# Will this change to a Trainium2 kernel pass its check?

The kernel runs 3 model parts in a row (tinystar, lstm, stablelm) on the 8 cores of one Trainium2 chip. It is written with Tile and Bass and kept as a source tree under src/, which a build step joins into one file. The check builds it, runs it in the instruction-level simulator with the race detector on, and compares the outputs with a reference. The source before the change passes.

## The change

~~~diff
--- a/src/common/stream.py
+++ b/src/common/stream.py
@@ -1,11 +1,28 @@
+import math
 from src.common.order import SYNC
 RING, DEPTH = 3, 3
 class Stream:
     def __init__(self, env):
-        self.env, self.count, self.gate = env, 0, None
+        self.env, self.count, self.gate, self.queue = env, 0, None, []
         self.ring = [[env.tc.alloc_semaphore(f"stream{i}_{j}") for j in range(DEPTH)] for i in range(RING)]
     def hold(self, inst):
         self.gate = inst
+    def later(self, loads):
+        self.queue.append(loads)
+    def pump(self, megabytes, after=None):
+        if after is not None:
+            self.hold(after)
+        while self.queue and megabytes > 0:
+            load = next(self.queue[0], None)
+            if load is None:
+                self.queue.pop(0)
+                continue
+            megabytes -= sum(math.prod(part.shape) for part, _, _ in load[1]) * 2e-6
+            self.issue([load])
+    def need(self, tiles, count):
+        while len(tiles) < count:
+            assert self.queue, "a load is missing from the queue"
+            self.pump(0.1)
     def issue(self, loads):
         for tile, parts in loads:
             pieces = [piece for part in parts for piece in cut(*part)]
--- a/src/lstm/layer.py
+++ b/src/lstm/layer.py
@@ -1,7 +1,7 @@
 from src.common.types import BF16, P
 from src.lstm import config as c
 from src.lstm.load import Weights, first_state
-from src.lstm.output import Slices, WholeBlock
+from src.lstm.output import Slices
 from src.lstm.step import Gates, advance
 class Lstm:
     def __init__(self, env, ins):
@@ -41,8 +41,6 @@
     def finish(self, i, gates):
         state = advance(self.env, gates, self.cell)
         self.env.exchange.gather(self.trail[:, :, i * c.SEQS : (i + 1) * c.SEQS], state[:])
-    def whole(self, j, banks):
-        return WholeBlock(self.env, self.w, j, banks)
     def slice_loads(self):
         self.slices = Slices(self.env, self.w)
         return self.slices.loads(self.ins, self.x)
--- a/src/lstm/load.py
+++ b/src/lstm/load.py
@@ -17,16 +17,11 @@
             out=self.pick[:], in_=self.pick[:], pattern=[[-1, 4], [0, c.PAIR]], compare_op=ALU.is_equal,
             fill=0.0, base=0, channel_multiplier=1,
         )
-        self.rows = arena.tile("l.rows", [1, c.HIDDEN], BF16)
-        nc.gpsimd.dma_start(out=self.rows[:], in_=self.ins["lstm_b_o"].rearrange("(n p) -> n p", n=1))
     def gate_loads(self):
         self.w_back = self.env.arena.tile("l.wback", [P, c.KB, 4, P], BF16)
         self.w_in = self.env.arena.tile("l.win", [P, c.KB, 4, P], BF16)
         for t, name in ((self.w_back, "lstm_w_back"), (self.w_in, "lstm_w_in")):
             yield t, [(t[:, :, i, :], blocks(self.ins[name][:, self.gate_cols(gate)]), 1) for i, gate in enumerate(c.GATES)]
-    def out_loads(self):
-        self.w_o = self.env.arena.tile("l.wo", [P, c.KB, c.HIDDEN], BF16)
-        yield self.w_o, [(self.w_o[:], blocks(self.ins["lstm_w_o"]), 8)]
 def first_state(env, ins):
     nc, arena, eye = env.nc, env.arena, env.consts.ident[0 : c.SEQS, 0 : c.SEQS]
     raw = arena.tile("l.h0raw", [c.SEQS, c.HIDDEN], BF16)
--- a/src/lstm/output.py
+++ b/src/lstm/output.py
@@ -1,36 +1,14 @@
 from src.common.stream import blocks
 from src.common.types import BF16, F32, P
 from src.lstm import config as c
-def add_x(env, out, x, j, k, source=None):
+def add_x(env, out, x, j):
     for n in range(2):
         half, slot = divmod(c.SKIP + 2 * j + n, c.SLOTS)
-        src = source[:, half, slot, :] if source is not None else x[half][:, slot, k % c.X_BLOCKS, :]
         rows = slice(n * c.CHUNK, (n + 1) * c.CHUNK)
-        env.nc.tensor.matmul(out[rows], lhsT=src, rhs=env.consts.ident[:], start=False, stop=True, skip_group_check=True)
-class WholeBlock:
-    def __init__(self, env, w, j, banks):
-        self.env, self.w, self.j = env, w, j
-        self.acc = [env.arena.bank(b, [P, 512], F32, "rows") for b in banks]
-    def residual(self, x):
-        for half, acc in enumerate(self.acc):
-            cols = slice(half * 512, (half + 1) * 512)
-            self.env.nc.tensor.matmul(acc[:], lhsT=self.env.consts.ones[0:1, :], rhs=self.w.rows[0:1, cols], start=True, stop=True)
-            for k in range(4):
-                add_x(self.env, acc[:, k * P : (k + 1) * P], x, self.j, 4 * half + k)
-    def trail(self, half, blocks, trail):
-        cols = slice(half * 512, (half + 1) * 512)
-        for k in blocks:
-            rows = trail[:, k, self.j * P : (self.j + 1) * P]
-            self.env.nc.tensor.matmul(self.acc[half][:], lhsT=rows, rhs=self.w.w_o[:, k, cols], start=False, stop=True, skip_group_check=True)
-    def store(self, half, out):
-        cols = slice(half * 512, (half + 1) * 512)
-        if half:
-            self.env.nc.scalar.copy(out[:, cols], self.acc[half][:])
-        else:
-            self.env.nc.vector.tensor_copy(out[:, cols], self.acc[half][:])
+        env.nc.tensor.matmul(out[rows], lhsT=x[:, half, slot, :], rhs=env.consts.ident[:], start=False, stop=True, skip_group_check=True)
 class Slices:
     def __init__(self, env, w):
-        self.env, self.w = env, w
+        self.env, self.w, self.there = env, w, []
     def loads(self, ins, x):
         env, at = self.env, self.env.ds(self.env.pid * P, P)
         self.w_o = env.arena.tile("l.wos", [P, c.KB, P], BF16)
@@ -39,12 +17,14 @@
         yield self.row, [(self.row[:], ins["lstm_b_o"][at].rearrange("(n p) -> n p", n=1), 1)]
         self.x = env.arena.tile("l.slice", [P, 2, c.SLOTS, c.CHUNK], BF16)
         mine = [half[:, :, env.ds(env.pid % c.X_BLOCKS, 1), :].rearrange("p r one t -> p r (one t)") for half in x]
+        self.there.append(self.x)
         yield self.x, [(self.x[:, i], src, 1) for i, src in enumerate(mine)]
     def block(self, j, trail, bank):
         env, nc = self.env, self.env.nc
+        env.stream.need(self.there, 1)
         acc = env.arena.bank(bank, [P, P], F32, "slice")
         nc.tensor.matmul(acc[:], lhsT=env.consts.ones[0:1, :], rhs=self.row[:], start=True, stop=True)
-        add_x(env, acc[:], None, j, 0, source=self.x)
+        add_x(env, acc[:], self.x, j)
         for k in range(c.KB):
             rows = trail[:, k, j * P : (j + 1) * P]
             nc.tensor.matmul(acc[:], lhsT=rows, rhs=self.w_o[:, k, :], start=False, stop=True, skip_group_check=True)
--- a/src/lstm/plan.py
+++ b/src/lstm/plan.py
@@ -5,8 +5,6 @@
     return [
         Region("l.win", c.KB * 512 * 2, "t1.att", "values"),
         Region("l.wback", c.KB * 512 * 2, "t1.att", "values"),
-        Region("l.wo", c.KB * c.HIDDEN * 2, "t1.att", "early"),
-        Region("l.rows", c.HIDDEN * 2, "begin", "early"),
         Region("l.gates", 128 * 2, "begin", "values"),
         Region("l.pick", 4 * c.PAIR * 2, "begin", "values"),
         Region("l.h0raw", c.HIDDEN * 2, "begin", "begin"),
@@ -17,9 +15,10 @@
         Region("l.x0", x, "t1.up", "early"),
         Region("l.x1", x, "t1.up", "values"),
         Region("l.trail", c.KB * c.ROWS * 2, "t1.up", "end"),
-        Region("l.slice", 2 * c.SLOTS * c.CHUNK * 2, "early", "end"),
+        Region("l.slice", 2 * c.SLOTS * c.CHUNK * 2, "hand", "end"),
+        Region("l.mine", 128 * 2, "hand", "early"),
         Region("l.part", 5 * 128 * 2, "values", "end"),
-        Region("l.wos", c.KB * 128 * 2, "early", "end"),
+        Region("l.wos", c.KB * 128 * 2, "hand", "end"),
         Region("l.bos", 128 * 2, "begin", "end"),
     ]
 
--- a/src/lstm/step.py
+++ b/src/lstm/step.py
@@ -26,7 +26,7 @@
         cols = slice((i % 2) * c.SEQS, (i % 2 + 1) * c.SEQS)
         for g in range(4):
             for k in range(c.KB):
-                self.add(self.acc[g // 2][:, g % 2, cols], self.w.w_back[:, k, g, :], state(k))
+                self.last = self.add(self.acc[g // 2][:, g % 2, cols], self.w.w_back[:, k, g, :], state(k))
         return [acc[:, :, cols] for acc in self.acc]
 def advance(env, gates, cell):
     nc = env.nc
--- a/src/schedule.py
+++ b/src/schedule.py
@@ -1,4 +1,5 @@
 from contextlib import ExitStack
+from itertools import islice
 from src.common import consts
 from src.common.arena import Arena
 from src.common.env import Env
@@ -15,6 +16,7 @@
 from src.tinystar import plan as tinystar_plan
 from src.tinystar.layer import TinyStar
 STAGES = ["begin", "t0.att", "t0.up", "t0.down", "t1.att", "t1.up", "t1.down", "hand", "early", "qkv", "scores", "values", "end"]
+WINDOW = 1.1
 STATE = 5.9
 def regions():
     return consts.regions() + tinystar_plan.regions() + lstm_plan.regions() + stablelm_plan.regions()
@@ -43,14 +45,15 @@
     stable.begin()
     stream.issue(w[1].up_loads())
     tiny.mlp_up(0)
-    stream.issue(w[1].down_loads())
+    down = w[1].down_loads()
+    stream.issue(islice(down, 3))
     tiny.mlp_down(0)
     stream.hold(tiny.project(1))
+    stream.issue(down)
     stream.issue(lstm.w.gate_loads())
-    stream.issue(lstm.w.out_loads())
     stream.issue(stable.keys.loads("t1.att"))
     tiny.attend(1)
-    env.exchange.open(lstm.shared() + stable.shared() + homes, 15)
+    env.exchange.open(lstm.shared() + stable.shared() + homes, 16)
     stream.issue(stable.keys.loads("t1.up"))
     tiny.mlp_up(1)
     stream.issue(stable.keys.loads("t1.down"))
@@ -59,32 +62,27 @@
     nc, rows = env.nc, tiny.result()
     weave = Weave(env, 7)
     part = env.arena.tile("l.part", [P, 5, P], BF16)
-    def store_x(x):
-        nc.scalar.dma_start(out=outs[1][0:P, :], in_=x[:, 0:1024])
     def recurrence():
         lstm.open_pair(0)
         gates = lstm.recur(0)
         nc.scalar.preload_act_table_set("exp_and_others")
         yield 3.0
         yield Wait(6.5)
-        env.stream.hold(lstm.drive(steps=1, first=0))
-        for loads in (stable.keys.loads("hand"), stable.w.qkv_loads(), lstm.slice_loads()):
-            env.stream.issue(loads)
+        here = lstm.drive(steps=1, first=0)
+        env.stream.pump(WINDOW, after=here)
         lstm.finish(0, gates)
         yield 2.5
         lstm.drive(steps=1, first=1)
         yield 2.5
         yield Wait(3.4)
         for i in range(1, lstm_config.STEPS):
-            lstm.finish(i, lstm.recur(i))
+            gates = lstm.recur(i)
+            env.stream.pump(WINDOW if i + 1 < lstm_config.STEPS else 1e9, after=lstm.gates.last)
+            lstm.finish(i, gates)
             yield 1.8
             wait = STATE
             if i == 1:
-                nc.scalar.dma_start(out=y0[:, 0, :], in_=rows[:])
-                env.exchange.to_first(y0, rows[:])
-                block = lstm.whole(0, (4, 5))
-                block.residual(lstm.x)
-                weave.add(1, stablelm(block), STATE)
+                weave.add(1, stablelm(), STATE)
             if i == 6:
                 weave.add(2, others(), STATE + 1.5)
             if i % 2 and i + 1 < lstm_config.STEPS:
@@ -94,23 +92,34 @@
                 wait -= 3.2
             yield Wait(wait)
         yield from row_slices(env, lstm, part, y1, range(5, 6))
-    def stablelm(block):
-        yield from stable.start(block, store_x, lstm.trail)
+    def stablelm():
+        mine = env.arena.tile("l.mine", [P, P], BF16)
+        nc.vector.tensor_copy(mine[:], lstm.slice_block(0, 4)[:])
+        env.exchange.gather(stable.x[:].rearrange("b (r n) -> b r n", r=8), mine[:])
+        yield 1.0
+        yield Wait(5.5)
+        nc.scalar.dma_start(out=outs[1][0:P, :], in_=stable.x[:])
+        yield from stable.start()
         for _ in keys:
             pass
         yield from stable.attention()
         yield from stable.finish(outs[2])
     def others():
+        nc.scalar.dma_start(out=y0[:, 0, :], in_=rows[:])
+        env.exchange.to_first(y0, rows[:])
         yield from row_slices(env, lstm, part, y1, range(1, 5))
         store_tokens(env, y0, outs[0])
         store_rows(env, y1, outs[1], 1, 5)
     with by_hand(env.tc):
         lstm.take(rows)
         stable.open()
+        for loads in (stable.keys.loads("hand"), stable.w.qkv_loads(), lstm.slice_loads(), stable.value_loads("hand")):
+            env.stream.later(loads)
         keys = stable.keys.turn()
         weave.add(0, recurrence())
         weave.add(3, keys)
         weave.run()
+        env.stream.pump(1e9)
         store_rows(env, y1, outs[1], 5, 6)
 def row_slices(env, lstm, part, home, blocks):
     for j in blocks:
--- a/src/stablelm/config.py
+++ b/src/stablelm/config.py
@@ -9,6 +9,6 @@
 RES = 4
 PIECES = 16
 PER = SEQS // PIECES
-KEYS_BY = (("t1.att", 3), ("t1.up", 7), ("t1.down", 12), ("hand", 16))
-VALUES_BY = (("qkv", 3), ("scores", 14), ("values", 16))
+KEYS_BY = (("t1.att", 6), ("t1.up", 9), ("t1.down", 12), ("hand", 16))
+VALUES_BY = (("hand", 4), ("scores", 14), ("values", 16))
 
--- a/src/stablelm/layer.py
+++ b/src/stablelm/layer.py
@@ -10,35 +10,28 @@
         self.keys, self.values = Keys(env, ins["stablelm_k_past"]), []
     def shared(self):
         self.all = self.env.arena.tile("s.all", [P, 8, 2, c.SEQS], BF16)
-        return [self.all[:], self.ys]
+        self.x = self.env.arena.tile("s.x", [P, c.HALF], BF16)
+        return [self.all[:], self.ys, self.x[:]]
     def begin(self):
         self.w.biases()
     def open(self):
         self.qz = self.env.arena.tile("s.qz", [P, c.HEADS, 2, c.SEQS], BF16)
         self.env.nc.gpsimd.memset(self.qz[:], 0.0)
-    def start(self, block, store_x, trail):
-        env, nc, w = self.env, self.env.nc, self.w
-        x = env.arena.tile("s.x", [P, c.WIDTH], BF16)
-        for half in range(2):
-            for k in range(0, 8, 4):
-                block.trail(half, range(k, k + 4), trail)
-                yield 1.1
-            block.store(half, x)
-        store_x(x)
-        env.stream.issue(self.value_loads("qkv"))
-        nc.gpsimd.tensor_copy(x[:, c.HALF :], x[:, 0 : c.HALF])
+    def start(self):
+        env, nc, w, x = self.env, self.env.nc, self.w, self.x
         self.res = env.arena.tile("s.res", [P, c.SHARD], BF16)
-        nc.scalar.dma_start(out=self.res[:], in_=x[:, env.ds(env.pid * c.SHARD, c.SHARD)])
+        nc.scalar.dma_start(out=self.res[:], in_=x[:, env.ds(env.pid % 4 * c.SHARD, c.SHARD)])
         hat = qkv.norm_rows(env, x)
         yield Wait(5.0)
         h = qkv.norm_turned(env, w, hat)
         yield 0.5
         yield Wait(2.4)
+        env.stream.need(w.qkv, 4)
         qk, self.val = yield from qkv.project(env, w, h)
         qkv.rotate(env, w, qk)
         dup = qkv.double_queries(env, qk)
         self.snew = qkv.new_scores(env, qk)
-        env.stream.issue(self.value_loads("scores"))
+        env.stream.later(self.value_loads("scores"))
         yield Wait(2.4)
         qkv.turn_queries(env, dup, self.qz)
         yield 0.4
@@ -48,8 +41,8 @@
         sc = yield from attend.scores(env, self.qz, self.keys.pieces)
         pz = env.arena.tile("s.pz", [P, 2, c.HEADS, 2, c.SEQS], BF16)
         nc.gpsimd.memset(pz[:], 0.0)
-        env.stream.issue(self.value_loads("values"))
-        env.stream.issue(w.out_loads())
+        env.stream.later(self.value_loads("values"))
+        env.stream.later(w.out_loads())
         yield Wait(0.8)
         s = attend.turn_scores(env, sc)
         yield 1.1
@@ -59,15 +52,17 @@
         half = attend.new_values(env, pnew, self.val)
         yield 1.6
         yield Wait(1.4)
+        env.stream.need(self.values, c.PIECES)
         accs = yield from attend.products(env, self.values, pz)
         mix = attend.combine(env, accs, half)
         env.exchange.gather(self.all[:].rearrange("p r k b -> p r (k b)"), mix[:].rearrange("p k b -> p (k b)"))
         yield Wait(7.5)
     def finish(self, out):
         env, nc = self.env, self.env.nc
+        env.stream.need(self.w.o, 1)
         acc = env.arena.bank(5, [P, c.SHARD], F32, "y")
         for k in range(c.KB):
-            nc.tensor.matmul(acc[:], lhsT=self.all[:, k // 2, k % 2, :], rhs=self.w.o[:, k, :], start=k == 0, stop=k == c.KB - 1)
+            nc.tensor.matmul(acc[:], lhsT=self.all[:, k // 2, k % 2, :], rhs=self.w.o[0][:, k, :], start=k == 0, stop=k == c.KB - 1)
         y = env.arena.tile("s.y", [P, c.SHARD], BF16)
         nc.vector.tensor_add(y[:], acc[:], self.res[:])
         yield 2.5
--- a/src/stablelm/load.py
+++ b/src/stablelm/load.py
@@ -3,7 +3,7 @@
 from src.stablelm import config as c
 class Weights:
     def __init__(self, env, ins):
-        self.env, self.ins = env, ins
+        self.env, self.ins, self.qkv, self.o = env, ins, [], []
     def biases(self):
         nc, arena, ins = self.env.nc, self.env.arena, self.ins
         self.rows = arena.tile("s.rows", [1, 3, c.SHARD], BF16)
@@ -24,11 +24,15 @@
         self.turn = arena.tile("s.turn", [P, 2, c.TURN], F32)
         nc.vector.tensor_copy(self.turn[:], spread[:])
     def qkv_loads(self):
-        self.qkv = self.env.arena.tile("s.wqkv", [P, c.KB, 3, c.SHARD], BF16)
-        yield self.qkv, [(self.qkv[:, :, i, :], blocks(self.ins[f"stablelm_w_{n}"]), 4) for i, n in enumerate("qkv")]
+        for q in range(4):
+            t = self.env.arena.tile(f"s.wqkv{q}", [P, c.KB // 4, 3, c.SHARD], BF16)
+            rows = slice(q * c.WIDTH // 4, (q + 1) * c.WIDTH // 4)
+            self.qkv.append(t)
+            yield t, [(t[:, :, i, :], blocks(self.ins[f"stablelm_w_{n}"][rows]), 1) for i, n in enumerate("qkv")]
     def out_loads(self):
-        self.o = self.env.arena.tile("s.wo", [P, c.KB, c.SHARD], BF16)
-        yield self.o, [(self.o[:], blocks(self.ins["stablelm_w_o"]), 4)]
+        t = self.env.arena.tile("s.wo", [P, c.KB, c.SHARD], BF16)
+        self.o.append(t)
+        yield t, [(t[:], blocks(self.ins["stablelm_w_o"]), 4)]
 def cache_piece(env, past, name, i):
     tile = env.arena.tile(name, [P, c.PER, 256], BF16)
     rows = past[i * c.PER : (i + 1) * c.PER].rearrange("b h s e -> b (h s e)").rearrange("b (p f) -> p b f", p=P)
@@ -46,6 +50,7 @@
     def turn(self):
         env, nc, turns = self.env, self.env.nc, 0
         for i in range(c.PIECES):
+            env.stream.need(self.pieces, i + 1)
             for n in range(0, c.PER, 4):
                 turned = env.arena.bank(self.BANKS[turns % 2], [P, 4, 256], BF16, "kt")
                 part = self.pieces[i][:, n : n + 4, :]
--- a/src/stablelm/plan.py
+++ b/src/stablelm/plan.py
@@ -3,13 +3,12 @@
 def regions():
     piece = c.PER * 256 * 2
     out = [
-        Region("s.wqkv", c.KB * 3 * c.SHARD * 2, "hand", "qkv"),
         Region("s.wo", c.KB * c.SHARD * 2, "values", "end"),
         Region("s.rows", 3 * c.SHARD * 2, "begin", "qkv"),
         Region("s.stack", 128 * 2, "begin", "begin"),
         Region("s.cols", 32 * 4, "begin", "qkv"),
         Region("s.turn", 2 * c.TURN * 4, "begin", "qkv"),
-        Region("s.x", c.WIDTH * 2, "early", "end"),
+        Region("s.x", c.HALF * 2, "t1.up", "end"),
         Region("s.hat", c.HALF * 2, "qkv", "qkv"),
         Region("s.h", c.KB * c.SEQS * 2, "qkv", "qkv"),
         Region("s.qk", 2 * c.SHARD * 4, "qkv", "qkv"),
@@ -31,6 +30,7 @@
         Region("s.y", c.SHARD * 2, "values", "end"),
         Region("s.res", c.SHARD * 2, "qkv", "end"),
     ]
+    out += [Region(f"s.wqkv{q}", c.KB // 4 * 3 * c.SHARD * 2, "hand", "qkv") for q in range(4)]
     since = lambda table, i: next(stage for stage, n in table if i < n)
     out += [Region(f"s.k{i}", piece, since(c.KEYS_BY, i), "scores") for i in range(c.PIECES)]
     out += [Region(f"s.v{i}", piece, since(c.VALUES_BY, i), "values") for i in range(c.PIECES)]
--- a/src/stablelm/qkv.py
+++ b/src/stablelm/qkv.py
@@ -25,7 +25,7 @@
         acc = arena.bank(bank, [P, n, c.SHARD], F32, "qkv")
         nc.tensor.matmul(acc[:], lhsT=env.consts.ones[0:1, :], rhs=w.rows[:, part, :], start=True, stop=False)
         for k in range(c.KB):
-            nc.tensor.matmul(acc[:], lhsT=h[:, k, :], rhs=w.qkv[:, k, part, :], start=False, stop=k == c.KB - 1)
+            nc.tensor.matmul(acc[:], lhsT=h[:, k, :], rhs=w.qkv[k // 4][:, k % 4, part, :], start=False, stop=k == c.KB - 1)
             if k % 4 == 3:
                 yield 0.55 * n
         flat = acc[:].rearrange("b i n -> b (i n)")
~~~

## Review

The change replaces the WholeBlock path with a slice block and a gather into s.x, and puts later loads into a queue. What does src/schedule.py show of the order of stages, streams, exchanges and weave threads before the change?

~~~text
$ cat -n src/schedule.py | sed -n '1,80p'
1	from contextlib import ExitStack
2	from src.common import consts
3	from src.common.arena import Arena
4	from src.common.env import Env
5	from src.common.exchange import Exchange
6	from src.common.order import by_hand
7	from src.common.stream import Stream
8	from src.common.types import BF16, P
9	from src.common.weave import Wait, Weave
10	from src.lstm import config as lstm_config
11	from src.lstm import plan as lstm_plan
12	from src.lstm.layer import Lstm
13	from src.stablelm import plan as stablelm_plan
14	from src.stablelm.layer import StableLm
15	from src.tinystar import plan as tinystar_plan
16	from src.tinystar.layer import TinyStar
17	STAGES = ["begin", "t0.att", "t0.up", "t0.down", "t1.att", "t1.up", "t1.down", "hand", "early", "qkv", "scores", "values", "end"]
18	STATE = 5.9
19	def regions():
20	    return consts.regions() + tinystar_plan.regions() + lstm_plan.regions() + stablelm_plan.regions()
21	def run(tc, ins, outs):
22	    with ExitStack() as stack:
23	        env = Env(tc, stack, Arena(tc, stack, regions(), STAGES))
24	        env.consts = consts.Consts(env.arena)
25	        env.stream = Stream(env)
26	        tiny, lstm, stable = TinyStar(env, ins), Lstm(env, ins), StableLm(env, ins)
27	        y0 = tc.nc.dram_tensor("y0_rows", [P, 8, 768], BF16)[:, :, :]
28	        y1 = tc.nc.dram_tensor("y1_parts", [P, 8, 5 * P], BF16)[:, :, :]
29	        env.exchange = Exchange(env)
30	        env.exchange.open(tiny.shared(), 2)
31	        tokens(env, tiny, lstm, stable, ins, [y0, y1])
32	        steps(env, tiny, lstm, stable, y0, y1, outs)
33	        env.exchange.close()
34	def tokens(env, tiny, lstm, stable, ins, homes):
35	    w, stream = tiny.w, env.stream
36	    tiny.begin(ins)
37	    stream.issue(w[0].query_loads())
38	    stream.hold(tiny.project(0))
39	    for loads in (w[0].out_loads, w[0].up_loads, w[0].down_loads, w[1].query_loads, w[1].out_loads):
40	        stream.issue(loads())
41	    tiny.attend(0)
42	    lstm.begin()
43	    stable.begin()
44	    stream.issue(w[1].up_loads())
45	    tiny.mlp_up(0)
46	    stream.issue(w[1].down_loads())
47	    tiny.mlp_down(0)
48	    stream.hold(tiny.project(1))
49	    stream.issue(lstm.w.gate_loads())
50	    stream.issue(lstm.w.out_loads())
51	    stream.issue(stable.keys.loads("t1.att"))
52	    tiny.attend(1)
53	    env.exchange.open(lstm.shared() + stable.shared() + homes, 15)
54	    stream.issue(stable.keys.loads("t1.up"))
55	    tiny.mlp_up(1)
56	    stream.issue(stable.keys.loads("t1.down"))
57	    tiny.mlp_down(1)
58	def steps(env, tiny, lstm, stable, y0, y1, outs):
59	    nc, rows = env.nc, tiny.result()
60	    weave = Weave(env, 7)
61	    part = env.arena.tile("l.part", [P, 5, P], BF16)
62	    def store_x(x):
63	        nc.scalar.dma_start(out=outs[1][0:P, :], in_=x[:, 0:1024])
64	    def recurrence():
65	        lstm.open_pair(0)
66	        gates = lstm.recur(0)
67	        nc.scalar.preload_act_table_set("exp_and_others")
68	        yield 3.0
69	        yield Wait(6.5)
70	        env.stream.hold(lstm.drive(steps=1, first=0))
71	        for loads in (stable.keys.loads("hand"), stable.w.qkv_loads(), lstm.slice_loads()):
72	            env.stream.issue(loads)
73	        lstm.finish(0, gates)
74	        yield 2.5
75	        lstm.drive(steps=1, first=1)
76	        yield 2.5
77	        yield Wait(3.4)
78	        for i in range(1, lstm_config.STEPS):
79	            lstm.finish(i, lstm.recur(i))
80	            yield 1.8
~~~

The lines show the old recurrence thread up to the first lines of its step loop. The hazards are SBUF regions placed by stage and lost write-after-read waits on late loads. How does the arena place regions?

~~~text
$ cat -n src/common/arena.py | sed -n '1,56p'
1	import random
2	from dataclasses import dataclass
3	from src.common.types import BANK_BYTES
4	SBUF_BYTES = 186 * 1024
5	ALIGN = 64
6	TRIES = 20000
7	@dataclass(frozen=True)
8	class Region:
9	    name: str
10	    bytes: int
11	    first: str
12	    last: str
13	def first_fit(order):
14	    placed, where = [], {}
15	    for name, size, first, last in order:
16	        offset = 0
17	        for lo, hi in sorted((o, o + s) for o, s, b, e in placed if b <= last and first <= e):
18	            if offset + size <= lo:
19	                break
20	            offset = max(offset, hi)
21	        placed.append((offset, size, first, last))
22	        where[name] = offset
23	    return where, max(o + s for o, s, _, _ in placed)
24	def layout(regions, stages, limit):
25	    at = {s: n for n, s in enumerate(stages)}
26	    order = [(r.name, -(-r.bytes // ALIGN) * ALIGN, at[r.first], at[r.last]) for r in regions]
27	    assert len({r[0] for r in order}) == len(order), "arena: a region is listed twice"
28	    order.sort(key=lambda r: (-r[3], r[2], -r[1]))
29	    where, high = first_fit(order)
30	    rand = random.Random(0)
31	    for _ in range(TRIES):
32	        if high <= limit:
33	            return where
34	        other = order[:]
35	        other.insert(rand.randrange(len(other)), other.pop(rand.randrange(len(other))))
36	        there, top = first_fit(other)
37	        if top <= high:
38	            order, where, high = other, there, top
39	    raise ValueError(f"arena: the plan needs {high} bytes, {limit} are there")
40	class Arena:
41	    def __init__(self, tc, stack, regions, stages):
42	        self.tc, self.nc = tc, tc.nc
43	        self.regions = {r.name: r for r in regions}
44	        self.where = layout(regions, stages, SBUF_BYTES)
45	        self.sbuf = stack.enter_context(tc.sbuf_pool(name="arena", bufs=1))
46	        self.psum = stack.enter_context(tc.psum_pool(name="banks", bufs=1))
47	    def tile(self, name, shape, dtype):
48	        size = dtype_bytes(dtype)
49	        for n in shape[1:]:
50	            size *= n
51	        assert size <= self.regions[name].bytes, f"{name}: {size} bytes asked, {self.regions[name].bytes} planned"
52	        return self.sbuf.tile(list(shape), dtype, name=name.replace(".", "_"), tag=name, offset=self.where[name])
53	    def bank(self, first, shape, dtype, name="acc"):
54	        return self.psum.tile(list(shape), dtype, name=f"{name}_b{first}", tag=f"bank{first}", offset=first * BANK_BYTES)
55	def dtype_bytes(dtype):
56	    return {"bfloat16": 2, "float32": 4, "int32": 4, "uint32": 4}[str(dtype).split(".")[-1]]
~~~

src/schedule.py imports by_hand from src/common/order.py. What do by_hand and SYNC do to the scheduler's order?

~~~text
$ cat -n src/common/order.py | sed -n '1,12p'
1	from concourse import mybir
2	from src.common.types import BANK_F32, F32, P
3	SYNC = mybir.DependencyInfo(mybir.DependencyClass.Sync, mybir.DependencyReason.DATA)
4	HAND = {mybir.EngineType.PE, mybir.EngineType.Activation, mybir.EngineType.DVE}
5	def by_hand(tc, engines=HAND):
6	    return tc.manual_schedule(engines=engines)
7	def after(tc, later, earlier, why):
8	    tc.add_manual_dep(later.ins, earlier.ins.name, SYNC, reason=why)
9	def keep_warm(env, bank, count):
10	    scratch = env.arena.bank(bank, [P, BANK_F32], F32, "warm")
11	    for _ in range(count):
12	        env.nc.tensor.matmul(scratch[:], lhsT=env.consts.ident[:], rhs=env.consts.wide[:], start=True, stop=True)
~~~

src/schedule.py imports Wait and Weave from src/common/weave.py. In what order does the weave run its threads?

~~~text
$ cat -n src/common/weave.py | sed -n '1,36p'
1	from dataclasses import dataclass
2	from src.common.order import keep_warm
3	WARM_US, WARM_MOST = 0.3, 12
4	@dataclass(frozen=True)
5	class Wait:
6	    us: float
7	@dataclass
8	class Lane:
9	    chain: object
10	    rank: int
11	    ready: float
12	class Weave:
13	    def __init__(self, env, warm_bank):
14	        self.env, self.warm_bank, self.now, self.lanes = env, warm_bank, 0.0, []
15	    def add(self, rank, chain, after=0.0):
16	        self.lanes.append(Lane(chain, rank, self.now + after))
17	        self.lanes.sort(key=lambda lane: lane.rank)
18	    def run(self):
19	        while self.lanes:
20	            lane = next((lane for lane in self.lanes if lane.ready <= self.now + 1e-6), None)
21	            if lane is None:
22	                self.idle(min(lane.ready for lane in self.lanes))
23	                continue
24	            cost = next(lane.chain, None)
25	            if cost is None:
26	                self.lanes.remove(lane)
27	            elif isinstance(cost, Wait):
28	                lane.ready = self.now + cost.us
29	            else:
30	                self.now += cost
31	                lane.ready = self.now
32	    def idle(self, until):
33	        count = int((until - self.now) / WARM_US) - 1
34	        if count > 0:
35	            keep_warm(self.env, self.warm_bank, min(count, WARM_MOST))
36	        self.now = until
~~~

The files show a first-fit arena by stage and the weave lanes. New hazard: the rows store moves from i == 1 to others() at i == 6. Until which stage does the rows region live?

~~~text
$ cat -n src/tinystar/plan.py | sed -n '1,40p'
1	from src.common.arena import Region
2	from src.tinystar import config as c
3	def regions():
4	    out = [
5	        Region("t.x", c.WIDTH * 4, "begin", "t1.down"),
6	        Region("t.xin", c.WIDTH * 2, "begin", "t0.att"),
7	        Region("t.hat", c.WIDTH * 2, "begin", "t1.up"),
8	        Region("t.h", c.WIDTH * 2, "begin", "t1.up"),
9	        Region("t.q", c.HEADS * 128 * 2, "begin", "t1.att"),
10	        Region("t.own", 2 * 128 * 2, "begin", "t1.att"),
11	        Region("t.v", 10 * 128 * 2, "begin", "t1.att"),
12	        Region("t.mix", c.WIDTH * 2, "begin", "t1.att"),
13	        Region("t.hid", c.HIDDEN * 2, "t0.up", "t1.down"),
14	        Region("t.which", 16 * 64 * 4, "begin", "begin"),
15	        Region("t.inv0", 2048, "begin", "t1.att"),
16	        Region("t.inv1", 2048, "begin", "t1.att"),
17	        Region("t.tri", 2 * 64 * 2, "begin", "t1.att"),
18	        Region("t.kv", 8 * 128 * 2, "begin", "t1.att"),
19	        Region("t.raw0", 8 * 256 * 2, "begin", "t0.att"),
20	        Region("t.raw1", 8 * 256 * 2, "begin", "t1.att"),
21	        Region("t.rows", c.LAYERS * c.WIDTH * 2, "begin", "t1.down"),
22	        Region("t.cols0", 128 * 4, "begin", "t1.down"),
23	        Region("t.cols1", 128 * 4, "begin", "t1.down"),
24	        Region("t.stack0", 128 * 2, "begin", "begin"),
25	        Region("t.stack1", 128 * 2, "begin", "begin"),
26	        Region("t.out", c.WIDTH * 2, "hand", "early"),
27	    ]
28	    out += [Region(f"t.p{i}", 1024, "begin", "t1.att") for i in range(6)]
29	    att = [("begin", "t0.att"), ("begin", "t1.att")]
30	    up = [("begin", "t0.up"), ("t0.up", "t1.up")]
31	    down = [("begin", "t0.down"), ("t0.down", "t1.down")]
32	    for l in range(c.LAYERS):
33	        out += [
34	            Region(f"t.wq{l}", c.KB * c.WIDTH * 2, *att[l]),
35	            Region(f"t.wkv{l}", c.KB * 2 * c.HEAD * 2, *att[l]),
36	            Region(f"t.wo{l}", c.KB * c.WIDTH * 2, *att[l]),
37	        ]
38	        out += [Region(f"t.wup{l}.{i}", c.HIDDEN * 2, *up[l]) for i in range(c.PIECES)]
39	        out += [Region(f"t.wdown{l}.{i}", c.DOWN_BLOCKS * c.WIDTH * 2, *down[l]) for i in range(c.PIECES)]
40	    return out
~~~

The stable plan is seen only in the diff. Which stable regions begin at qkv, scores and values, and with what byte counts?

~~~text
$ cat -n src/stablelm/plan.py | sed -n '1,37p'
1	from src.common.arena import Region
2	from src.stablelm import config as c
3	def regions():
4	    piece = c.PER * 256 * 2
5	    out = [
6	        Region("s.wqkv", c.KB * 3 * c.SHARD * 2, "hand", "qkv"),
7	        Region("s.wo", c.KB * c.SHARD * 2, "values", "end"),
8	        Region("s.rows", 3 * c.SHARD * 2, "begin", "qkv"),
9	        Region("s.stack", 128 * 2, "begin", "begin"),
10	        Region("s.cols", 32 * 4, "begin", "qkv"),
11	        Region("s.turn", 2 * c.TURN * 4, "begin", "qkv"),
12	        Region("s.x", c.WIDTH * 2, "early", "end"),
13	        Region("s.hat", c.HALF * 2, "qkv", "qkv"),
14	        Region("s.h", c.KB * c.SEQS * 2, "qkv", "qkv"),
15	        Region("s.qk", 2 * c.SHARD * 4, "qkv", "qkv"),
16	        Region("s.prod", c.SHARD * 4, "qkv", "qkv"),
17	        Region("s.by0", 2 * 128 * 4, "qkv", "qkv"),
18	        Region("s.by1", 2 * 128 * 4, "qkv", "qkv"),
19	        Region("s.val", c.SHARD * 4, "qkv", "values"),
20	        Region("s.qdup", 2 * c.SHARD * 2, "qkv", "qkv"),
21	        Region("s.qz", c.SEQS * 8 * 2, "hand", "scores"),
22	        Region("s.pz", c.SEQS * 16 * 2, "scores", "values"),
23	        Region("s.sc", c.RES * c.SEQS * 4, "scores", "scores"),
24	        Region("s.e", c.RES * c.SEQS * 4, "scores", "values"),
25	        Region("s.p", c.RES * c.SEQS * 2, "scores", "values"),
26	        Region("s.new", c.SHARD * 4, "values", "values"),
27	        Region("s.half", c.HEADS * c.SEQS * 4, "values", "values"),
28	        Region("s.odd", c.HEADS * c.SEQS * 4, "values", "values"),
29	        Region("s.mix", 2 * c.SEQS * 2, "values", "values"),
30	        Region("s.all", 16 * c.SEQS * 2, "t1.up", "end"),
31	        Region("s.y", c.SHARD * 2, "values", "end"),
32	        Region("s.res", c.SHARD * 2, "qkv", "end"),
33	    ]
34	    since = lambda table, i: next(stage for stage, n in table if i < n)
35	    out += [Region(f"s.k{i}", piece, since(c.KEYS_BY, i), "scores") for i in range(c.PIECES)]
36	    out += [Region(f"s.v{i}", piece, since(c.VALUES_BY, i), "values") for i in range(c.PIECES)]
37	    return out
~~~

The need calls depend on where the tile lists are appended relative to the yield. In which order do cache_piece, Keys.loads and Keys.turn append, yield and read?

~~~text
$ cat -n src/stablelm/load.py | sed -n '1,61p'
1	from src.common.stream import blocks
2	from src.common.types import BF16, F32, P
3	from src.stablelm import config as c
4	class Weights:
5	    def __init__(self, env, ins):
6	        self.env, self.ins = env, ins
7	    def biases(self):
8	        nc, arena, ins = self.env.nc, self.env.arena, self.ins
9	        self.rows = arena.tile("s.rows", [1, 3, c.SHARD], BF16)
10	        for i, n in enumerate("qkv"):
11	            nc.gpsimd.dma_start(out=self.rows[:, i, :], in_=ins[f"stablelm_b_{n}"].rearrange("(n p) -> n p", n=1))
12	        stack = arena.tile("s.stack", [32, P], BF16)
13	        for i, n in enumerate(("g_a", "b_a")):
14	            nc.gpsimd.dma_start(out=stack[16 * i : 16 * i + 16, :], in_=ins["stablelm_" + n].rearrange("(n p) -> n p", p=P))
15	        turned = arena.bank(7, [P, 32], BF16, "cols")
16	        nc.tensor.transpose(turned[:], stack[:], self.env.consts.ident[0:32, 0:32])
17	        self.cols = arena.tile("s.cols", [P, 32], F32)
18	        nc.vector.tensor_copy(self.cols[:], turned[:])
19	        both = self.env.small([1, 2, c.TURN], BF16, "angles")
20	        for i, n in enumerate(("cos", "sin")):
21	            nc.gpsimd.dma_start(out=both[:, i, :], in_=ins["stablelm_" + n])
22	        spread = arena.bank(6, [P, 2, c.TURN], F32, "angles")
23	        nc.tensor.matmul(spread[:], lhsT=self.env.consts.ones[0:1, :], rhs=both[:], start=True, stop=True)
24	        self.turn = arena.tile("s.turn", [P, 2, c.TURN], F32)
25	        nc.vector.tensor_copy(self.turn[:], spread[:])
26	    def qkv_loads(self):
27	        self.qkv = self.env.arena.tile("s.wqkv", [P, c.KB, 3, c.SHARD], BF16)
28	        yield self.qkv, [(self.qkv[:, :, i, :], blocks(self.ins[f"stablelm_w_{n}"]), 4) for i, n in enumerate("qkv")]
29	    def out_loads(self):
30	        self.o = self.env.arena.tile("s.wo", [P, c.KB, c.SHARD], BF16)
31	        yield self.o, [(self.o[:], blocks(self.ins["stablelm_w_o"]), 4)]
32	def cache_piece(env, past, name, i):
33	    tile = env.arena.tile(name, [P, c.PER, 256], BF16)
34	    rows = past[i * c.PER : (i + 1) * c.PER].rearrange("b h s e -> b (h s e)").rearrange("b (p f) -> p b f", p=P)
35	    return tile, [(tile[:], rows, 1)]
36	class Keys:
37	    BANKS = (6, 7)
38	    def __init__(self, env, past):
39	        self.env, self.past, self.pieces = env, past, []
40	    def loads(self, stage):
41	        while len(self.pieces) < dict(c.KEYS_BY)[stage]:
42	            i = len(self.pieces)
43	            load = cache_piece(self.env, self.past, f"s.k{i}", i)
44	            self.pieces.append(load[0])
45	            yield load
46	    def turn(self):
47	        env, nc, turns = self.env, self.env.nc, 0
48	        for i in range(c.PIECES):
49	            for n in range(0, c.PER, 4):
50	                turned = env.arena.bank(self.BANKS[turns % 2], [P, 4, 256], BF16, "kt")
51	                part = self.pieces[i][:, n : n + 4, :]
52	                for b in range(4):
53	                    for blk in range(2):
54	                        half = slice(blk * P, (blk + 1) * P)
55	                        nc.tensor.transpose(turned[:, b, half], part[:, b, half], env.consts.ident[:])
56	                if turns % 3 == 2:
57	                    nc.scalar.copy(part, turned[:])
58	                else:
59	                    nc.vector.tensor_copy(part, turned[:])
60	                turns += 1
61	                yield 0.6
~~~

The change makes s.x half as wide. Which columns and tiles do norm_rows, norm_turned and the other steps of qkv read, and into which banks?

~~~text
$ cat -n src/stablelm/qkv.py | sed -n '1,74p'
1	from src.common.norm import gain_bias, normalize, row_stats, turn_rows
2	from src.common.types import ALU, AX, BF16, F32, P
3	from src.stablelm import config as c
4	BANKS = (4, 5)
5	def norm_rows(env, x):
6	    mean, rstd = row_stats(env, x, (slice(0, 512), slice(512, 1024)), c.EPS)
7	    hat = env.arena.tile("s.hat", [P, c.HALF], BF16)
8	    normalize(env, hat, x, mean, rstd, 512)
9	    return hat
10	def norm_turned(env, w, hat):
11	    h = env.arena.tile("s.h", [P, c.KB, P], BF16)
12	    for i, engine in enumerate(("dve", "act")):
13	        turned = env.arena.bank(BANKS[i], [P, 4, P], BF16, "turned")
14	        turn_rows(env.nc, turned, hat, env.consts.ident[:], range(4 * i, 4 * i + 4))
15	        for j in range(8):
16	            k = 4 * i + j % 4 + 8 * (j // 4)
17	            gain_bias(env.nc, engine, h[:, k, :], turned[:, j % 4, :], w.cols[:, k : k + 1], w.cols[:, 16 + k : 17 + k])
18	    return h
19	def project(env, w, h):
20	    nc, arena = env.nc, env.arena
21	    qk = arena.tile("s.qk", [P, 2, c.HEADS, c.HEAD], F32)
22	    val = arena.tile("s.val", [P, c.HEADS, c.HEAD], F32)
23	    for bank, part in zip(BANKS, (slice(0, 2), slice(2, 3))):
24	        n = part.stop - part.start
25	        acc = arena.bank(bank, [P, n, c.SHARD], F32, "qkv")
26	        nc.tensor.matmul(acc[:], lhsT=env.consts.ones[0:1, :], rhs=w.rows[:, part, :], start=True, stop=False)
27	        for k in range(c.KB):
28	            nc.tensor.matmul(acc[:], lhsT=h[:, k, :], rhs=w.qkv[:, k, part, :], start=False, stop=k == c.KB - 1)
29	            if k % 4 == 3:
30	                yield 0.55 * n
31	        flat = acc[:].rearrange("b i n -> b (i n)")
32	        if n == 2:
33	            nc.vector.tensor_copy(qk[:].rearrange("b i h e -> b (i h e)"), flat)
34	        else:
35	            nc.scalar.copy(val[:].rearrange("b h e -> b (h e)"), flat)
36	    return qk, val
37	def rotate(env, w, qk):
38	    nc = env.nc
39	    v = qk[:].rearrange("b i h e -> b (i h) e")
40	    pair = v[:, :, 0 : 2 * c.TURN].rearrange("b g (two n) -> b g two n", two=2)
41	    shape = [P, 8, 2, c.TURN]
42	    by = []
43	    for i in range(2):
44	        t = env.arena.tile(f"s.by{i}", shape, F32)
45	        angle = w.turn[:, i, :].unsqueeze(1).unsqueeze(1).broadcast_to(shape)
46	        nc.vector.tensor_tensor(t[:], pair, angle, op=ALU.mult)
47	        by.append(t)
48	    nc.vector.tensor_sub(pair[:, :, 0, :], by[0][:, :, 0, :], by[1][:, :, 1, :])
49	    nc.vector.tensor_add(pair[:, :, 1, :], by[0][:, :, 1, :], by[1][:, :, 0, :])
50	def new_scores(env, qk):
51	    nc = env.nc
52	    prod = env.arena.tile("s.prod", [P, c.HEADS, c.HEAD], F32)
53	    nc.gpsimd.tensor_tensor(prod[:], qk[:, 0], qk[:, 1], op=ALU.mult)
54	    out = env.small([P, c.HEADS], F32, "snew")
55	    nc.vector.tensor_reduce(out[:], prod[:], axis=AX.X, op=ALU.add)
56	    return out
57	def double_queries(env, qk):
58	    dup = env.arena.tile("s.qdup", [P, c.HEADS, 2, c.HEAD], BF16)
59	    env.nc.vector.tensor_copy(dup[:, :, 0, :], qk[:, 0])
60	    env.nc.scalar.copy(dup[:, :, 1, :], qk[:, 0])
61	    return dup
62	def turn_queries(env, dup, qz):
63	    nc = env.nc
64	    for i in range(2):
65	        turned = env.arena.bank(BANKS[i], [P, 2, P], BF16, "qt")
66	        for h in range(2):
67	            nc.tensor.transpose(turned[:, h, :], dup[:, 2 * i + h].rearrange("b two e -> b (two e)"), env.consts.ident[:])
68	        heads = slice(2 * i, 2 * i + 2)
69	        for r in range(2):
70	            rows = slice(64 * r, 64 * r + 64)
71	            if i:
72	                nc.scalar.copy(qz[rows, heads, r], turned[rows])
73	            else:
74	                nc.vector.tensor_copy(qz[rows, heads, r], turned[rows])
~~~

The plan gives t.out the stages hand to early, while the diff reads rows in others() from i == 6. Does result() in src/tinystar/layer.py return the tile t.out that the plan releases after stage early?

~~~text
$ cat -n src/tinystar/layer.py | sed -n '79,86p'
79	    def mlp_down(self, l):
80	        with by_hand(self.env.tc):
81	            down(self.env, self.w[l], self.hid, self.x)
82	    def result(self):
83	        out = self.env.arena.tile("t.out", [P, c.WIDTH], BF16)
84	        self.env.nc.vector.tensor_copy(out[:, 0:384], self.x[:, 0:384])
85	        self.env.nc.scalar.copy(out[:, 384:], self.x[:, 384:])
86	        return out
~~~

result() at src/tinystar/layer.py lines 83 to 86 returns t.out. The arena passes an explicit offset and a tag to the pool. Which docs lines describe release, a pool offset, and a use after a slot is handed on?

~~~text
$ grep -rnE 'offset=|[Rr]eleas|after its|no longer|stale' docs
(library or docs, not printed)
~~~

The docs grep pointed to docs/trainium-docs/programming-models/02-tile.md lines 48 to 65. What does a tile's first write wait for, and may an older overlapped tile still be read afterwards?

~~~text
$ cat -n docs/trainium-docs/programming-models/02-tile.md | sed -n '46,66p'
(library or docs, not printed)
~~~

Line 246 of the same docs file says a release depends on all accessors of the tile. Where does this file speak of a deadlock, a cycle or an error when a tile is used after an overlapping tile was written?

~~~text
$ grep -rnE '[Dd]eadlock|cycle of|later tile|earlier tile' docs/trainium-docs/programming-models/02-tile.md
(library or docs, not printed)
~~~

Lines 46 to 65 of the Tile page say that, where tiles placed with offset= overlap, the first write to a tile is held back until every tile that was written before it on those bytes has been used for the last time; line 206 names the manual-order deadlock. Do the moved rows reads deadlock?

## Verdict

1. The change moves two reads of rows, the y0 DMA and exchange.to_first (t.out, src/tinystar/layer.py 83) from i == 1 to others(), added at i == 6, but src/tinystar/plan.py 26 still ends t.out at early.
2. Before, these reads stood ahead of the code of the StableLM thread in program order, so the reuse waits could be met.
3. By the weave's costs, the DVE copy into s.qk (qkv.py 33) is emitted near 56.7, before step 6 near 58.4. others() starts no earlier than 60.2 + 7.4 = 67.6.
4. Plain first fit puts t.out on bytes of s.qk and s.prod. Its height comes out about 700 bytes over the limit of arena.py 4, so the random search likely runs. The exact offsets are open, but with little room left at scores, overlap with a qkv or scores tile remains likely. Out of memory is unlikely but not closed.
5. The s.qk write then waits for the last use of t.out. The late uses include the ACT DMA in others(), placed after the ACT copy at qkv.py 60, which reads s.qk. The hand order closes a cycle.
6. The need calls precede the reads; pieces are appended before the yield. Reuse of the ring semaphores stays open, since the library side was not read.
7. The cycle weighs most: the build likely reports a deadlock.

Forecast: deadlock.

## The check

~~~text
tile_stack_tinystar_lstm_stablelm.py: 31 modules, 1467 lines
E   concourse.bass_interp.DeadlockException: Deadlock detected!
E   Tile s_v15_4164 (needed by I-4968, InstRemoteWaitInc from src/common/stream.py:32) is waiting for a slot of tag 's.v15' of pool 'arena' (bufs=1); live tiles on the bytes of that tag's free slots: s_k2_1413.
E   Tile s_wo_4452 (needed by I-4973, InstRemoteWaitInc from src/common/stream.py:32) is waiting for a slot of tag 's.wo' of pool 'arena' (bufs=1); live tiles on the bytes of that tag's free slots: s_k0_1403, s_k1_1408.
E   Tile s_v14_4159 (needed by I-4963, InstRemoteWaitInc from src/common/stream.py:32) is waiting for a slot of tag 's.v14' of pool 'arena' (bufs=1); live tiles on the bytes of that tag's free slots: s_k5_1428, s_k6_1701.
E   Tile s_v7_3374 (needed by I-4928, InstRemoteWaitInc from src/common/stream.py:32) is waiting for a slot of tag 's.v7' of pool 'arena' (bufs=1); live tiles on the bytes of that tag's free slots: s_wqkv2_2656.
E   Tile s_v11_3394 (needed by I-4948, InstRemoteWaitInc from src/common/stream.py:32) is waiting for a slot of tag 's.v11' of pool 'arena' (bufs=1); live tiles on the bytes of that tag's free slots: s_wqkv3_2687.
E   Tile s_v4_3359 (needed by I-4913, InstRemoteWaitInc from src/common/stream.py:32) is waiting for a slot of tag 's.v4' of pool 'arena' (bufs=1); live tiles on the bytes of that tag's free slots: s_wqkv0_2467, s_wqkv1_2647.
E   Tile s_v5_3364 (needed by I-4918, InstRemoteWaitInc from src/common/stream.py:32) is waiting for a slot of tag 's.v5' of pool 'arena' (bufs=1); live tiles on the bytes of that tag's free slots: s_wqkv1_2647.
E   Tile s_pz_3784 (needed by I-3785, InstMemset from src/stablelm/layer.py:43) is waiting for a slot of tag 's.pz' of pool 'arena' (bufs=1); live tiles on the bytes of that tag's free slots: s_wqkv0_2467.
E   Tile s_v8_3379 (needed by I-4933, InstRemoteWaitInc from src/common/stream.py:32) is waiting for a slot of tag 's.v8' of pool 'arena' (bufs=1); live tiles on the bytes of that tag's free slots: s_wqkv2_2656.
E   Tile s_h_3013 (needed by I-3032, InstActivation from src/common/norm.py:26) is waiting for a slot of tag 's.h' of pool 'arena' (bufs=1); live tiles on the bytes of that tag's free slots: t_out_2030.
E   Tile qkv_b4_3049 (needed by I-3050, InstMatmult from src/stablelm/qkv.py:26) is waiting for a slot of tag 'bank4' of pool 'banks' (bufs=1); all of that tag's slots are held by turned_b4_3014.
E   If the tiles on a line above must be live at the same time, raise bufs= for their tag or give some of them another tag.
E   If tiles on the same bytes must be live at the same time, give one of them other bytes, for example with offset= or a larger ring window.
Core 0 deadlocked waiting for tile slot s_v15_4164 (space=SB, bytes=524288, tag=Some("s.v15_arena_95")) in I-4968
Core 0 deadlocked waiting for tile slot s_wo_4452 (space=SB, bytes=1048576, tag=Some("s.wo_arena_95")) in I-4973
Core 0 deadlocked waiting for tile slot s_v14_4159 (space=SB, bytes=524288, tag=Some("s.v14_arena_95")) in I-4963
Core 0 deadlocked waiting for tile slot s_v7_3374 (space=SB, bytes=524288, tag=Some("s.v7_arena_95")) in I-4928
Core 0 deadlocked waiting for tile slot s_v11_3394 (space=SB, bytes=524288, tag=Some("s.v11_arena_95")) in I-4948
Core 0 deadlocked waiting for tile slot s_v4_3359 (space=SB, bytes=524288, tag=Some("s.v4_arena_95")) in I-4913
Core 0 deadlocked waiting for tile slot s_v5_3364 (space=SB, bytes=524288, tag=Some("s.v5_arena_95")) in I-4918
Core 0 deadlocked waiting for tile slot s_pz_3784 (space=SB, bytes=524288, tag=Some("s.pz_arena_95")) in I-3785
Core 0 deadlocked waiting for tile slot s_v8_3379 (space=SB, bytes=524288, tag=Some("s.v8_arena_95")) in I-4933
Core 0 deadlocked waiting for tile slot s_h_3013 (space=SB, bytes=524288, tag=Some("s.h_arena_95")) in I-3032
Core 0 deadlocked waiting for tile slot s_h_3013 (space=SB, bytes=524288, tag=Some("s.h_arena_95")) in I-3019
Core 0 deadlocked waiting for tile slot qkv_b4_3049 (space=PSUM, bytes=262144, tag=Some("bank4_banks_98")) in I-3050
(cores stuck: [0]; every core's waits and its program are in check.log)
1 failed
~~~

## Finding the cause

The check printed a build deadlock: s_h, needed by norm.py line 26, waits for the bytes held by t_out, and s.v, s.pz and bank4 waits are listed beside it. Does keeping t.out apart until stage values end the cycle, and does the plan still fit the limit?

The message names s_h waiting for the bytes of t_out. src/tinystar/plan.py line 26 ends t.out at early, so the arena may give its bytes to s.h, which lives in stage qkv. The change moved two reads of rows (the y0 DMA on ACT and exchange.to_first) from i == 1 to others(), which the weave starts after step 6, no earlier than about 67.6 by its costs, while s.h is written at about 44.4. The s.h write on ACT (norm.py line 26) needs all uses of t.out to be over, and the y0 DMA, one of them, stands later in the same hand order on ACT. This is a cycle. The waits on s_wqkv, s_k and bank4 tiles likely follow from it, since their readers stand behind s.h. The lines moved into others() set it off.

~~~diff
--- a/src/tinystar/plan.py
+++ b/src/tinystar/plan.py
@@ -23,7 +23,7 @@
         Region("t.cols1", 128 * 4, "begin", "t1.down"),
         Region("t.stack0", 128 * 2, "begin", "begin"),
         Region("t.stack1", 128 * 2, "begin", "begin"),
-        Region("t.out", c.WIDTH * 2, "hand", "early"),
+        Region("t.out", c.WIDTH * 2, "hand", "values"),
     ]
     out += [Region(f"t.p{i}", 1024, "begin", "t1.att") for i in range(6)]
     att = [("begin", "t0.att"), ("begin", "t1.att")]
~~~

The build likely finds a layout under 190464 bytes, as t.out adds 1536 bytes to the scores stage, which held about 185300. The s.h cycle should then be gone and the kernel likely passes. The remaining risk is the arena search failing.

~~~text
tile_stack_tinystar_lstm_stablelm.py: 31 modules, 1467 lines
Relative error of output 0 in the simulator: 4.519e-03
Relative error of output 1 in the simulator: 4.793e-03
Relative error of output 2 in the simulator: 5.906e-03
1 passed
~~~

## Why

The change moved two reads of rows (t.out), the y0 DMA on nc.scalar and exchange.to_first, from i == 1 in src/schedule.py to others(), added at i == 6. src/tinystar/plan.py still ended t.out at early, and the failed build shows s_h, a tile of stage qkv, waiting on the bytes of live t_out. The ACT write of s.h (norm.py line 26) stood ahead of the y0 DMA in ACT's hand order, yet waited for that use of t.out: a cycle. Extending t.out to values was the one edit, and that run passed. It could also shift other regions, and the two reads were not tried apart.

In these runs the build succeeded where the two reads came before the StableLM thread's code or t.out's region lasted until values, and failed where neither held.

Read before the verdict: src/schedule.py:1-80, src/common/arena.py:1-56, src/common/order.py:1-12, src/common/weave.py:1-36, src/tinystar/plan.py:1-40, src/stablelm/plan.py:1-37, src/stablelm/load.py:1-61, src/stablelm/qkv.py:1-74, src/tinystar/layer.py:79-86, docs/trainium-docs/programming-models/02-tile.md:46-66.
